# Will this change to a Trainium2 kernel pass its check?

The kernel runs 3 model parts in a row (tinyllama, hgrn, minicpm2) on the 8 cores of one Trainium2 chip. It is written with Tile and Bass and kept as a source tree under src/, which a build step joins into one file. The check builds it, runs it in the instruction-level simulator with the race detector on, and compares the outputs with a reference. The source before the change passes.

## The change

~~~diff
--- a/src/schedule.py
+++ b/src/schedule.py
@@ -85,18 +85,14 @@
     wave = t_ffn.gate_up(kit, 1).wave_steps(4)
     steps.run(wave[:1])
     h_enter.fold_gain(kit)
-    steps.run(wave[1:3])
-    t_ffn.close(kit, 0)
-    h_enter.send(kit, 0)
-    steps.run(wave[3:])
+    steps.run(wave[1:])
     push(h_ffn.down_loads(kit))
-    h_enter.send_sums(kit, 0)
     t_ffn.down(kit, 1)
-    send_mix = project(kit, 0)[1]
-    t_ffn.close(kit, 1)
-    h_enter.send(kit, 1)
-    send_mix()
-    h_enter.send_sums(kit, 1)
+    for c in range(COUNT):
+        t_ffn.close(kit, c)
+        h_enter.send(kit, c)
+        h_enter.send_sums(kit, c)
+    project(kit, 0)[1]()
     mark, send_mix = project(kit, 1)
     send_mix()
     push(m_qkv.loads(kit) + m_oproj.loads(kit) + m_ffn.loads(kit, "gate"), after=mark)
~~~

## Review

The diff moves t_ffn.close, h_enter.send and h_enter.send_sums for chunk 0 after t_ffn.down for chunk 1 and moves project(kit, 0) behind both chunks. This read of src/schedule.py asks how the names used around the hunk are imported.

~~~text
$ cat -n src/schedule.py | sed -n '1,80p'
1	from src.common import boxes, consts, outputs, steps, workspace
2	from src.common.arena import Arena
3	from src.common.banks import Banks
4	from src.common.chunks import COUNT
5	from src.common.evac import Evac
6	from src.common.exchange import Line
7	from src.common.kit import Kit
8	from src.common.outputs import Outputs
9	from src.common.stream import Stream
10	from src.common.types import PE, POOL
11	from src.hgrn import enter as h_enter
12	from src.hgrn import ffn as h_ffn
13	from src.hgrn import oproj as h_oproj
14	from src.hgrn import plan as h_plan
15	from src.hgrn import project as h_project
16	from src.hgrn import vectors as h_vectors
17	from src.minicpm2 import attention as m_attention
18	from src.minicpm2 import cache as m_cache
19	from src.minicpm2 import close as m_close
20	from src.minicpm2 import ffn as m_ffn
21	from src.minicpm2 import oproj as m_oproj
22	from src.minicpm2 import plan as m_plan
23	from src.minicpm2 import qkv as m_qkv
24	from src.minicpm2 import setup as m_setup
25	from src.tinyllama import attention as t_attention
26	from src.tinyllama import embed as t_embed
27	from src.tinyllama import ffn as t_ffn
28	from src.tinyllama import oproj as t_oproj
29	from src.tinyllama import plan as t_plan
30	from src.tinyllama import qkv as t_qkv
31	from src.tinyllama import vectors as t_vectors
32	def run(tc, ins, outs):
33	    plan = [*consts.PLAN, *workspace.PLAN, *boxes.PLAN, *outputs.PLAN, *t_plan.PLAN, *h_plan.PLAN, *m_plan.PLAN]
34	    with tc.sbuf_pool(name="arena", bufs=1) as sbuf, tc.psum_pool(name="banks", bufs=1) as psum:
35	        arena = Arena(sbuf, plan)
36	        mail = boxes.Boxes(arena)
37	        kit = Kit(tc, tc.nc, ins, outs, arena, Banks(psum), Stream(tc), mail, Line(tc, mail.all()))
38	        with tc.manual_schedule(engines={PE, POOL}):
39	            first_loads(kit)
40	            first_layer(kit)
41	            third_layer(kit, second_layer(kit))
42	def first_loads(kit):
43	    push = kit.stream.push
44	    push(t_embed.loads(kit))
45	    kit.start()
46	    push(t_embed.small_loads(kit) + t_qkv.loads(kit))
47	    kit.find_core()
48	    push(t_oproj.loads(kit))
49	def vectors(kit):
50	    t_vectors.add(kit)
51	    h_vectors.add(kit)
52	    m_setup.vectors(kit)
53	    return kit.vectors.loads()
54	def first_layer(kit):
55	    push = kit.stream.push
56	    t_qkv.double_key(kit)
57	    t_embed.run(kit)
58	    t_qkv.run(kit)
59	    loads = t_ffn.loads(kit)
60	    push(vectors(kit) + m_cache.key_loads(kit) + loads[:4])
61	    t_attention.start(kit)
62	    t_attention.scores(kit, 1)
63	    t_attention.scores(kit, 0)
64	    t_attention.mix(kit, 1)
65	    t_attention.scores(kit, 2)
66	    t_attention.mix(kit, 0)
67	    t_oproj.send(kit, 0)
68	    t_attention.mix(kit, 2)
69	    t_oproj.send(kit, 1)
70	    kit.vectors.finish()
71	    h_project.biases(kit)
72	    m_setup.matrices(kit)
73	    evac = Evac(kit.nc)
74	    m_cache.turn_keys(kit, evac, range(0, 6))
75	    for c in range(COUNT):
76	        t_oproj.run(kit, c)
77	    m_cache.turn_keys(kit, evac, range(6, 12))
78	    wave = t_ffn.gate_up(kit, 0).wave_steps(4)
79	    mark = wave[0]()
80	    push(loads[4:] + t_ffn.down_loads(kit) + h_project.loads(kit) + h_oproj.loads(kit) + h_ffn.loads(kit), after=mark)
~~~

The lines stop at 80 and show that chunk 0 of t_ffn.gate_up begins in first_layer and that the layers run inside manual_schedule for PE and POOL (line 38), but not the hunk itself. This read asks what runs from line 81 on, before and after the hunk.

~~~text
$ cat -n src/schedule.py | sed -n '80,150p'
80	    push(loads[4:] + t_ffn.down_loads(kit) + h_project.loads(kit) + h_oproj.loads(kit) + h_ffn.loads(kit), after=mark)
81	    steps.run(wave[1:])
82	    t_ffn.down(kit, 0)
83	def second_layer(kit):
84	    push = kit.stream.push
85	    wave = t_ffn.gate_up(kit, 1).wave_steps(4)
86	    steps.run(wave[:1])
87	    h_enter.fold_gain(kit)
88	    steps.run(wave[1:3])
89	    t_ffn.close(kit, 0)
90	    h_enter.send(kit, 0)
91	    steps.run(wave[3:])
92	    push(h_ffn.down_loads(kit))
93	    h_enter.send_sums(kit, 0)
94	    t_ffn.down(kit, 1)
95	    send_mix = project(kit, 0)[1]
96	    t_ffn.close(kit, 1)
97	    h_enter.send(kit, 1)
98	    send_mix()
99	    h_enter.send_sums(kit, 1)
100	    mark, send_mix = project(kit, 1)
101	    send_mix()
102	    push(m_qkv.loads(kit) + m_oproj.loads(kit) + m_ffn.loads(kit, "gate"), after=mark)
103	    for c in range(COUNT):
104	        h_oproj.run(kit, c)
105	    behind, ahead = (h_ffn.gate_up(kit, c) for c in range(COUNT))
106	    behind.held = True
107	    up = ahead.steps()
108	    push(m_cache.value_loads(kit), after=up[0]())
109	    m_setup.blanks(kit)
110	    steps.run(up[1:])
111	    steps.run(behind.steps()[:2])
112	    rest = h_ffn.down(kit, 0).steps()
113	    steps.run(h_ffn.down(kit, 1).steps())
114	    with kit.tc.issue_after(m_qkv.enter(kit).ins):
115	        m_qkv.double(kit)
116	        steps.run(behind.steps()[2:])
117	    behind.send()
118	    return rest
119	def project(kit, c):
120	    groups = h_project.steps(kit, c)
121	    first = groups[0]()
122	    kept = outputs.keep(kit, c, kit.kept["h_in"][c][0])
123	    steps.run(groups[1:])
124	    return first, lambda: h_oproj.send(kit, c, after=kept)
125	def third_layer(kit, rest):
126	    done = Outputs(kit)
127	    tok = done.turn(1, kit.kept["h_y"][1])
128	    mark = m_qkv.run(kit)
129	    kit.stream.push(m_ffn.loads(kit, "up") + m_ffn.down_loads(kit), after=mark)
130	    done.store(1, tok, kit.outs[1], after=mark)
131	    m_attention.scores(kit, meanwhile=lambda: outputs.store_kept(kit, 0, kit.outs[0]))
132	    m_attention.mix(kit)
133	    m_oproj.run(kit, meanwhile=lambda: steps.run(rest))
134	    m_ffn.run(kit, meanwhile=lambda: last_stores(kit, done))
135	    m_close.run(kit)
136	def last_stores(kit, done):
137	    done.store(0, done.turn(0, kit.kept["h_y"][0]), kit.outs[1])
138	    outputs.store_kept(kit, 1, kit.outs[0])
~~~

The import at line 11 places h_enter in src/hgrn/enter.py, whose send and send_sums the hunk moves, while fold_gain keeps its place after wave[:1]. This read asks which tiles, mail boxes and engines those functions use, and in what order per chunk.

~~~text
$ cat -n src/hgrn/enter.py | sed -n '1,70p'
1	from src.common import norms
2	from src.common.exchange import ROWS
3	from src.common.types import ACT
4	from src.hgrn.config import KT
5	def fold_gain(kit):
6	    w, gain = kit.kept["h_w_yuf"].tiles[0], kit.vectors.cols_of("h_g_a", KT)
7	    for k in range(KT):
8	        kit.nc.gpsimd.tensor_scalar_mul(w[:, k, :], w[:, k, :], gain[:, k : k + 1])
9	def send(kit, c):
10	    y, sq = kit.kept["t_y"][c], kit.take(f"h_sq0{c}")
11	    kit.nc.scalar.activation(sq[:], y[:], ACT.Square)
12	    y_all = kit.boxes.next(c)
13	    kit.line.gather(y_all, y[:])
14	    kit.kept["h_ready"] = (y_all, sq)
15	def send_sums(kit, c):
16	    (y_all, sq), ss = kit.kept.pop("h_ready"), kit.take(f"h_ss0{c}")
17	    norms.square_sums(kit, [sq[:, j, :] for j in range(2)], ss[:])
18	    ss_all = kit.boxes.next_row(c)
19	    kit.line.gather(ss_all, ss[:], ROWS)
20	    kit.kept.setdefault("h_in", []).append((y_all, ss_all))
~~~

The import at line 27 places t_ffn in src/tinyllama/ffn.py, and the diff moves its close for chunk 0 behind its down for chunk 1. This read asks which tiles gate_up, down and close use and whether chunk 0 and chunk 1 share any.

~~~text
$ cat -n src/tinyllama/ffn.py | sed -n '1,70p'
1	from src.common import glu, norms
2	from src.common.stream import Load, strips
3	from src.common.types import CORES, P
4	from src.common.weights import Weights, rows, zipped
5	from src.tinyllama.config import D, GU_PARTS, HID, HID_TILES, KT, REPEATED
6	STRIPS = 4
7	def loads(kit):
8	    kit.kept["t_w_gu"] = pair = [Weights(kit, f"t_w_{name}", KT, GU_PARTS) for name in ("gate", "up")]
9	    return zipped(*[w.loads((0, rows(kit.ins[f"tinyllama_w_{name}"])), count=2) for w, name in zip(pair, ("gate", "up"))])
10	def down_loads(kit):
11	    kit.kept["t_w_down"] = w = Weights(kit, "t_w_down", len(HID_TILES), len(HID_TILES))
12	    src, last = kit.ins["tinyllama_w_down"], w.tiles[-1]
13	    kit.nc.gpsimd.memset(last[0:REPEATED], 0.0)
14	    loads = [Load(tile, strips(tile[:, 0, :], src[lo : lo + P, :], STRIPS)) for tile, lo in zip(w.tiles, HID_TILES[:-1])]
15	    return loads + [Load(last, strips(last[REPEATED:P, 0, :], src[HID - P + REPEATED : HID, :], STRIPS))]
16	def gate_up(kit, c):
17	    gx_all, ss_all = kit.kept["t_feed"][c]
18	    rstd, hid = kit.take(f"t_rstd{c}"), kit.take(f"t_hid{c}")
19	    factors = norms.Factors(kit, ss_all, f"t_rstd_col{c}", rstd, D)
20	    feed = [(2 * r + j, gx_all[:, r, j, :]) for r in range(CORES) for j in range(2)]
21	    kit.kept.setdefault("t_hid", []).append(hid)
22	    return glu.GateUp(kit, feed, kit.kept["t_w_gu"], HID_TILES, factors, hid)
23	def down(kit, c):
24	    part, got = kit.boxes.spare(c), kit.boxes.next(c)
25	    glu.parts(kit, f"parts{c}", kit.kept["t_hid"][c], kit.kept["t_w_down"], part)
26	    kit.line.scatter(got, part)
27	    kit.kept.setdefault("t_got", []).append(got)
28	def close(kit, c):
29	    y = kit.take(f"t_y{c}")
30	    kit.kept.setdefault("t_y", []).append(y)
31	    return glu.close(kit, kit.kept["t_got"][c], kit.kept["t_x1"][c][:], y[:])
~~~

The change moves boxes.next(0) of send behind boxes.spare(1) and boxes.next(1) of t_ffn.down (ffn.py lines 23-27, enter.py line 12); lines 5-20 showed no bank there. Hazards open so far: a box reused while a gather or scatter still fills it, tiles h_sq00 and t_y0 placed over live ones, and banks of square_sums. Boxes come from src.common.boxes (schedule.py lines 1 and 36): which boxes does each chunk rotate through?

~~~text
$ cat -n src/common/boxes.py | sed -n '1,60p'
1	from src.common.arena import Buf, each
2	from src.common.chunks import BLOCK, COUNT, STARTS, T, TOKENS, WIDTHS
3	from src.common.types import BF16, CORES, P
4	HID_TILES = 4
5	PLAN = [
6	    *[b for i in range(2) for b in each(f"box{i}", (P, CORES, 2, T), BF16, "start", "end")],
7	    *[b for i in range(2) for b in each(f"row_box{i}", (CORES, 2, T), BF16, "start", "end")],
8	    Buf("hid_box", (P, CORES * HID_TILES * TOKENS), BF16, "start", "end"),
9	]
10	class Boxes:
11	    def __init__(self, arena):
12	        self.wide = [[arena.take(f"box{i}{c}") for i in range(2)] for c in range(COUNT)]
13	        self.rows = [[arena.take(f"row_box{i}{c}") for i in range(2)] for c in range(COUNT)]
14	        self.hid = arena.take("hid_box")
15	        self.turn, self.row_turn = [0] * COUNT, [0] * COUNT
16	    def all(self):
17	        pairs = [box for kind in (self.wide, self.rows) for pair in kind for box in pair]
18	        return [box[:] for box in (*pairs, self.hid)]
19	    def next(self, c, width=None, parts=2):
20	        box = self.wide[c][self.turn[c] % 2]
21	        self.turn[c] += 1
22	        width = width or WIDTHS[c]
23	        flat = box[:].rearrange("p r j t -> p (r j t)")
24	        return flat[:, 0 : CORES * parts * width].rearrange("p (r j t) -> p r j t", r=CORES, j=parts)
25	    def next_row(self, c):
26	        box = self.rows[c][self.row_turn[c] % 2]
27	        self.row_turn[c] += 1
28	        return box[:]
29	    def outputs(self):
30	        flat = self.hidden(COUNT - 1)[0:BLOCK].rearrange("p r i t -> p (r i t)")
31	        n = CORES * 2 * P
32	        spare = self.wide[COUNT - 1][self.turn[COUNT - 1] % 2]
33	        places = [flat[:, i : i + n] for i in range(0, flat.shape[1], n)] + [spare[0:BLOCK].rearrange("p r j t -> p (r j t)")]
34	        return [x.rearrange("p (r f) -> p r f", r=CORES) for x in places]
35	    def spare(self, c):
36	        n = CORES * 2
37	        return self.hid[:, n * STARTS[c] : n * (STARTS[c] + WIDTHS[c])].rearrange("p (r j t) -> p r j t", r=CORES, j=2)
38	    def hidden(self, c):
39	        n = CORES * HID_TILES
40	        return self.hid[:, n * STARTS[c] : n * (STARTS[c] + WIDTHS[c])].rearrange("p (r i t) -> p r i t", r=CORES, i=HID_TILES)
~~~

The lines of ffn.py and enter.py hand box, gather and scatter to kit.line, which schedule.py line 37 builds from Line of src.common.exchange. This read asks which semaphores gather and scatter use.

~~~text
$ cat -n src/common/exchange.py | sed -n '1,80p'
1	from src.common.stream import SYNC
2	from src.common.types import CORES
3	CHIP = [list(range(CORES))]
4	MOVES = 48
5	SPREAD = "R p j t -> S p R j t"
6	DEAL = "R p S j t -> S p R j t"
7	ROWS = "R p d t -> S (R p) d t"
8	class Line:
9	    def __init__(self, tc, boxes):
10	        self.tc = tc
11	        with tc.collective(replica_groups=CHIP, shared_outs=boxes, sems=MOVES, stream="line") as self.cc:
12	            self.cc.wait_entry_barrier(synchronizes=boxes)
13	            self.free = list(self.cc.sems)
14	    def gather(self, dst, src, pattern=SPREAD, after=None):
15	        self._move(dst, src, after, repeat=pattern)
16	    def scatter(self, dst, src, pattern=DEAL):
17	        self._move(dst, src, None, rearrange=pattern)
18	    def _move(self, dst, src, after, **form):
19	        sem = self.free.pop(0)
20	        inc = self.cc.remote_dma_broadcast_einops(dst, src, remote_sem=sem, **form)
21	        if after is not None:
22	            self.tc.add_manual_dep(self.cc.last_trigger.ins, after.ins.name, SYNC, reason="leave the DMA engines to the others")
23	        self.cc.wait_inc(sem, inc, acquire=[dst])
~~~

The lines of enter.py and ffn.py take tiles h_sq0, h_ss0, t_y and t_hid, and ffn.py calls glu.parts. This grep over src asks which lifetimes those tiles have in the arena, and where parts, square_sums and the banks are defined.

~~~text
$ grep -rnE 'h_sq0|h_ss0|t_y\b|t_y\{|t_y[01]|t_hid|t_x1|parts|square_sums|h_in\b|h_rstd|Banks|banks\.' src
src/minicpm2/close.py:3:from src.minicpm2.oproj import add_parts
src/minicpm2/close.py:7:    add_parts(kit, kit.kept.pop("m_last_all"), kit.kept.pop("m_x1")[:], y[:])
src/minicpm2/oproj.py:21:    return add_parts(kit, got, kit.kept["m_x"], x1[:])
src/minicpm2/oproj.py:22:def add_parts(kit, got, x, out):
src/schedule.py:3:from src.common.banks import Banks
src/schedule.py:37:        kit = Kit(tc, tc.nc, ins, outs, arena, Banks(psum), Stream(tc), mail, Line(tc, mail.all()))
src/schedule.py:122:    kept = outputs.keep(kit, c, kit.kept["h_in"][c][0])
src/common/kit.py:31:        return self.banks.take(ring, shape, **kw)
src/common/banks.py:4:class Banks:
src/common/weights.py:4:def part_sizes(n, parts):
src/common/weights.py:5:    return [(n * i // parts, n * (i + 1) // parts) for i in range(parts)]
src/common/weights.py:8:def bufs(name, k, n, parts, born, dies, p=P):
src/common/weights.py:9:    ends = [dies] * parts if isinstance(dies, str) else dies
src/common/weights.py:10:    return [Buf(f"{name}.{i}", (p, b - a, n), BF16, born, ends[i]) for i, (a, b) in enumerate(part_sizes(k, parts))]
src/common/weights.py:12:    def __init__(self, kit, name, k, parts, tiles=None):
src/common/weights.py:13:        self.ranges = part_sizes(k, parts)
src/common/weights.py:14:        self.tiles = tiles or [kit.take(f"{name}.{i}") for i in range(parts)]
src/common/boxes.py:19:    def next(self, c, width=None, parts=2):
src/common/boxes.py:24:        return flat[:, 0 : CORES * parts * width].rearrange("p (r j t) -> p r j t", r=CORES, j=parts)
src/common/glu.py:10:    def wave_steps(self, parts):
src/common/glu.py:11:        return [*[lambda n=n: self.wave(n, parts) for n in range(parts)], self.settle]
src/common/glu.py:12:    def wave(self, n, parts):
src/common/glu.py:17:        lo, hi = len(self.feed) * n // parts, len(self.feed) * (n + 1) // parts
src/common/glu.py:60:def parts(kit, name, hid, w_down, part):
src/common/pipeline.py:8:        ring = [self.banks.take("acc", shape) for _ in range(BANKS)]
src/common/pipeline.py:16:            for i, (parts, dst) in enumerate(groups):
src/common/pipeline.py:20:                for view, pairs in parts:
src/common/norms.py:18:def square_sums(kit, squares, row):
src/common/norms.py:29:        kit, (n, parts) = self.kit, self.col.shape
src/common/norms.py:30:        ps = kit.bank("tr", [n, parts])
src/common/norms.py:32:        for i in range(parts):
src/common/norms.py:42:    n, _, parts = halves.shape
src/common/norms.py:43:    ps = kit.bank("tr", [P, parts * n])
src/common/norms.py:44:    for i in range(parts):
src/tinyllama/plan.py:32:    *each("t_x1", (P, 2, T), F32, "t_mix", "h_project"),
src/tinyllama/plan.py:40:    *each("t_hid", (P, len(HID_TILES), T), BF16, "t_ffn", "h_project"),
src/tinyllama/plan.py:41:    *each("t_y", (P, 2, T), BF16, "t_ffn", "m_close"),
src/tinyllama/ffn.py:18:    rstd, hid = kit.take(f"t_rstd{c}"), kit.take(f"t_hid{c}")
src/tinyllama/ffn.py:21:    kit.kept.setdefault("t_hid", []).append(hid)
src/tinyllama/ffn.py:25:    glu.parts(kit, f"parts{c}", kit.kept["t_hid"][c], kit.kept["t_w_down"], part)
(63 lines in all)
~~~

The grep, cut at 40 of 63 lines, gave t_hid and t_x1 lifetimes to h_project (plan.py lines 32 and 40) but not the h_sq0 tiles; next and next_row (boxes.py lines 19-28) rotate per chunk, so each chunk's next order is unchanged, and exchange.py line 19 gives each move its own semaphore. Open: banks, square_sums, arena, POOL order. The grep named Banks in banks.py: how do its rings share banks?

~~~text
$ cat -n src/common/banks.py | sed -n '1,40p'
1	from concourse import mybir
2	BANK_BYTES = 2048
3	RINGS = {"acc": (0, 1, 2, 3, 4, 5), "wide": (0, 2, 4), "tr": (6, 7)}
4	class Banks:
5	    def __init__(self, pool):
6	        self.pool, self.turn, self.count = pool, dict.fromkeys(RINGS, 0), 0
7	    def take(self, ring, shape, dtype=mybir.dt.float32):
8	        bank = RINGS[ring][self.turn[ring] % len(RINGS[ring])]
9	        self.turn[ring] += 1
10	        self.count += 1
11	        return self.pool.tile(list(shape), dtype, name=f"{ring}{self.count}", offset=bank * BANK_BYTES)
~~~

Banks.take turns through fixed banks per ring, and acc and wide share banks 0, 2 and 4 (banks.py lines 3-11), so the order of takes sets which bank each tile gets. The grep placed wave_steps, settle and parts in src/common/glu.py lines 10-60. Which banks do gate_up, parts and close hold, and until which step?

~~~text
$ cat -n src/common/glu.py | sed -n '1,80p'
1	from src.common.matmul import accumulate
2	from src.common.types import ACT, P
3	class GateUp:
4	    def __init__(self, kit, feed, weights, tiles, factors, hid, box=None):
5	        self.kit, self.feed, self.weights, self.tiles, self.factors, self.hid = kit, feed, weights, tiles, factors, hid
6	        self.box = box
7	        self.waiting, self.held = [], False
8	    def steps(self):
9	        return [lambda i=i: self.tile(i) for i in range(len(self.tiles))]
10	    def wave_steps(self, parts):
11	        return [*[lambda n=n: self.wave(n, parts) for n in range(parts)], self.settle]
12	    def wave(self, n, parts):
13	        nc, t = self.kit.nc, self.hid.shape[-1]
14	        if n == 0:
15	            self.banks = [self.kit.bank("acc", [P, 2, t]) for _ in self.tiles]
16	            self.factors.sums()
17	        lo, hi = len(self.feed) * n // parts, len(self.feed) * (n + 1) // parts
18	        done = []
19	        for ps, first in zip(self.banks, self.tiles):
20	            for at, (k, x) in enumerate(self.feed[lo:hi], lo):
21	                for half, w in enumerate(self.weights):
22	                    last = at == len(self.feed) - 1
23	                    done.append(nc.tensor.matmul(ps[:, half, :], w.at(k, first, P), x, start=at == half == 0, stop=last, skip_group_check=True))
24	        if n == 0:
25	            self.factors.spread()
26	        return done[0]
27	    def settle(self):
28	        late = None
29	        for i, ps in enumerate(self.banks):
30	            now = self.halves(i, ps)
31	            late and late()
32	            late = now
33	        late()
34	    def tile(self, i):
35	        nc, lo, t = self.kit.nc, self.tiles[i], self.hid.shape[-1]
36	        if i == 0:
37	            self.factors.sums()
38	        ps = self.kit.bank("acc", [P, 2, t])
39	        for half, w in enumerate(self.weights):
40	            done = accumulate(nc, ps[:, half, :], [(w.at(k, lo, P), x) for k, x in self.feed])
41	        if i == 0:
42	            self.factors.spread()
43	        self.halves(i, ps)()
44	        return done
45	    def send(self):
46	        while self.waiting:
47	            i = self.waiting.pop(0)
48	            self.kit.line.gather(self.box[:, :, i : i + 2, :], self.hid[:, i : i + 2, :])
49	    def halves(self, i, ps):
50	        nc, t = self.kit.nc, self.hid.shape[-1]
51	        both, act = self.kit.glu_work(t)
52	        nc.vector.tensor_mul(both[:], ps[:], self.factors.out[:].unsqueeze(1).to_broadcast([P, 2, t]))
53	        nc.scalar.activation(act[:], both[:, 0, :], ACT.Silu)
54	        def join():
55	            self.made = nc.vector.tensor_mul(self.hid[:, i, :], act[:], both[:, 1, :])
56	            if self.box is not None and i % 2:
57	                self.waiting.append(i - 1)
58	                self.held or self.send()
59	        return join
60	def parts(kit, name, hid, w_down, part):
61	    tiles = range(hid.shape[1])
62	    def group(s):
63	        cols = [(2 * s + j) * P for j in range(2)]
64	        return [(lambda bank, j=j: bank[:, j, :], [(w_down.at(i, col, P), hid[:, i, :]) for i in tiles]) for j, col in enumerate(cols)]
65	    groups = [(group(s), part[:, s]) for s in range(part.shape[1])]
66	    kit.pipeline.run(name, groups, [P, 2, hid.shape[-1]], [hid, *w_down.tiles], kit.boxes.hid)
67	def close(kit, got, x1, out):
68	    nc = kit.nc
69	    ps = kit.bank("tr", list(x1.shape))
70	    for r in range(got.shape[1]):
71	        nc.tensor.matmul(ps[:].rearrange("p j t -> p (j t)"), kit.consts.ident[:], got[:, r].rearrange("p j t -> p (j t)"), start=r == 0, stop=r == got.shape[1] - 1)
72	    return nc.vector.tensor_add(out, ps[:], x1)
73	class Down:
74	    def __init__(self, kit, box, w_down, tiles, x1, out):
75	        self.kit, self.box, self.w, self.tiles, self.x1, self.out = kit, box, w_down, tiles, x1, out
76	        self.arrived = {}
77	    def steps(self):
78	        pairs = range(0, len(self.tiles), 2)
79	        return [*[lambda i=i: self.pair(i) for i in pairs], self.leave]
80	    def pair(self, first):
~~~

glu.py lines 14-17 hold one acc bank per hidden tile from wave 0 to settle (27-33), close takes a tr bank (69), and parts passes the work to kit.pipeline.run with kit.boxes.hid (66). The grep put a ring of acc banks in src/common/pipeline.py line 8. With close 0 no longer before the run of chunk 1, what semaphores, engines and waits does this pipeline use?

~~~text
$ cat -n src/common/pipeline.py | sed -n '1,70p'
1	BANKS = 4
2	class Pipeline:
3	    def __init__(self, tc, banks):
4	        self.tc, self.nc, self.banks = tc, tc.nc, banks
5	        self.filled, self.by_dve, self.by_act = (tc.alloc_semaphore(f"pipe_{name}") for name in ("filled", "dve", "act"))
6	    def run(self, name, groups, shape, reads, out):
7	        nc = self.nc
8	        ring = [self.banks.take("acc", shape) for _ in range(BANKS)]
9	        n = len(groups)
10	        done = {
11	            (self.filled, n): [t[:] for t in reads],
12	            (self.by_dve, (n + 1) // 2): [out[:], *[b[:] for b in ring[0::2]]],
13	            (self.by_act, n // 2): [out[:], *[b[:] for b in ring[1::2]]],
14	        }
15	        with self.tc.tile_critical(name=name, done=done):
16	            for i, (parts, dst) in enumerate(groups):
17	                bank, emptied = ring[i % BANKS], self.by_act if i % 2 else self.by_dve
18	                if i >= BANKS:
19	                    nc.tensor.wait_ge(emptied, (i - BANKS) // 2 + 1)
20	                for view, pairs in parts:
21	                    for k, (lhsT, rhs) in enumerate(pairs):
22	                        last = nc.tensor.matmul(view(bank), lhsT, rhs, start=k == 0, stop=k == len(pairs) - 1)
23	                last.then_inc(self.filled, 1)
24	                if i % 2:
25	                    nc.scalar.wait_ge(self.filled, i + 1)
26	                    nc.scalar.copy(dst, bank[:]).then_inc(emptied, 1)
27	                else:
28	                    nc.vector.wait_ge(self.filled, i + 1)
29	                    nc.vector.tensor_copy(dst, bank[:]).then_inc(emptied, 1)
~~~

Pipeline lines 5-29 keep three semaphores for every run, take four acc banks and count from one each time (19, 25, 28); the two parts runs of t_ffn.down stay in order, but close and square_sums no longer lie between. Whether the acc turn shifts depends on square_sums, which the grep put in src/common/norms.py line 18. Which ring do square_sums and Factors take, and are banks held past return?

~~~text
$ cat -n src/common/norms.py | sed -n '1,60p'
1	from src.common.types import ACT, ALU, P
2	EPS = 1e-6
3	def token_factors(kit, x, junks, out, width):
4	    nc = kit.nc
5	    for j, tile in enumerate(x):
6	        if j % 2 == 0:
7	            nc.scalar.activation(junks[0], tile[:], ACT.Square, accum_out=out[:, j : j + 1])
8	        else:
9	            nc.vector.scalar_tensor_tensor(junks[1], tile[:], 1.0, tile[:], ALU.mult, ALU.mult, accum_out=out[:, j : j + 1])
10	    finish(kit, out, out, 1.0 / width)
11	def finish(kit, out, sums, scale):
12	    nc = kit.nc
13	    nc.vector.tensor_scalar(out, sums, scale, EPS, ALU.mult, ALU.add)
14	    nc.gpsimd.tensor_tensor(out, out, kit.consts.minus_half[0 : out.shape[0]].to_broadcast(list(out.shape)), ALU.pow)
15	def split(kit, value, out):
16	    kit.nc.vector.tensor_copy(out[:, 0], value)
17	    kit.nc.vector.tensor_sub(out[:, 1], value, out[:, 0])
18	def square_sums(kit, squares, row):
19	    nc = kit.nc
20	    ps = kit.bank("tr", [1, row.shape[-1]])
21	    for i, sq in enumerate(squares):
22	        nc.tensor.matmul(ps[:], kit.consts.ones_col[0 : sq.shape[0], :], sq, start=i == 0, stop=i == len(squares) - 1)
23	    split(kit, ps[:], row)
24	class Factors:
25	    def __init__(self, kit, sums, name, out, width):
26	        self.kit, self.part_sums, self.out, self.width = kit, sums, out, width
27	        self.col, self.halves = kit.take(name), kit.take(f"{name}_split")
28	    def sums(self):
29	        kit, (n, parts) = self.kit, self.col.shape
30	        ps = kit.bank("tr", [n, parts])
31	        senders = self.part_sums.shape[0]
32	        for i in range(parts):
33	            for half in range(2):
34	                lhsT = self.part_sums[:, half, i * n : (i + 1) * n]
35	                kit.nc.tensor.matmul(ps[:, i : i + 1], lhsT, kit.consts.ones_col[0:senders, :], start=half == 0, stop=half == 1)
36	        finish(kit, self.col[:], ps[:], 1.0 / self.width)
37	        split(kit, self.col[:], self.halves)
38	    def spread(self):
39	        spread(self.kit, self.halves, self.out[:])
40	def spread(kit, halves, out):
41	    nc = kit.nc
42	    n, _, parts = halves.shape
43	    ps = kit.bank("tr", [P, parts * n])
44	    for i in range(parts):
45	        for half in range(2):
46	            lhsT = halves[:, half, i : i + 1].to_broadcast([n, P])
47	            nc.tensor.matmul(ps[:, i * n : (i + 1) * n], lhsT, kit.consts.ident[0:n, 0:n], start=half == 0, stop=half == 1)
48	    nc.scalar.copy(out, ps[:])
~~~

square_sums and Factors take tr, not acc (norms.py lines 20, 30, 43), and each reads its bank before returning (23, 36, 48). Still open is the arena: chunk 0's send now follows the push of h_ffn.down_loads, and t_x1 and the box are read later. How do born and dies place h_sq0, h_ss0, t_x1, t_y and h_w_down? Whether tile_critical resets the semaphores stays open.

~~~text
$ grep -rnE 'h_sq0|h_ss0|"h_w_down|"t_w_down|"t_hid"|"t_x1"|"t_y"|born|dies|PHASES|def take|offset' src
src/common/kit.py:28:    def take(self, name):
src/common/arena.py:14:    born: str
src/common/arena.py:15:    dies: str
src/common/arena.py:23:        return INDEX[self.born] <= INDEX[other.dies] and INDEX[other.born] <= INDEX[self.dies]
src/common/arena.py:24:def each(name, shape, dtype, born, dies):
src/common/arena.py:25:    return [Buf(f"{name}{c}", fill(shape, c), dtype, born, dies) for c in range(COUNT)]
src/common/arena.py:26:def split_col(name, born, dies):
src/common/arena.py:27:    out = each(name, (BLOCK, H), mybir.dt.float32, born, dies)
src/common/arena.py:28:    return out + [Buf(f"{name}{c}_split", fill((BLOCK, 2, H), c), mybir.dt.bfloat16, born, dies) for c in range(COUNT)]
src/common/arena.py:42:    order = sorted(bufs, key=lambda b: (b.bytes < SMALL, INDEX[b.born] - INDEX[b.dies], -b.bytes))
src/common/arena.py:62:    def take(self, name):
src/common/arena.py:64:        return self.pool.tile(list(b.shape), b.dtype, name=name, offset=self.at[name])
src/common/arena.py:67:        return self.pool.tile(list(b.shape), b.dtype, name=name, offset=self.at[name])
src/common/arena.py:68:    def take_chunks(self, name, count):
src/common/banks.py:7:    def take(self, ring, shape, dtype=mybir.dt.float32):
src/common/banks.py:11:        return self.pool.tile(list(shape), dtype, name=f"{ring}{self.count}", offset=bank * BANK_BYTES)
src/common/weights.py:8:def bufs(name, k, n, parts, born, dies, p=P):
src/common/weights.py:9:    ends = [dies] * parts if isinstance(dies, str) else dies
src/common/weights.py:10:    return [Buf(f"{name}.{i}", (p, b - a, n), BF16, born, ends[i]) for i, (a, b) in enumerate(part_sizes(k, parts))]
src/common/workspace.py:12:    def take(self):
src/tinyllama/plan.py:32:    *each("t_x1", (P, 2, T), F32, "t_mix", "h_project"),
src/tinyllama/plan.py:39:    *weights.bufs("t_w_down", len(HID_TILES), D, len(HID_TILES), "start", "h_project"),
src/tinyllama/plan.py:40:    *each("t_hid", (P, len(HID_TILES), T), BF16, "t_ffn", "h_project"),
src/tinyllama/plan.py:41:    *each("t_y", (P, 2, T), BF16, "t_ffn", "m_close"),
src/tinyllama/ffn.py:11:    kit.kept["t_w_down"] = w = Weights(kit, "t_w_down", len(HID_TILES), len(HID_TILES))
src/tinyllama/ffn.py:21:    kit.kept.setdefault("t_hid", []).append(hid)
src/tinyllama/ffn.py:25:    glu.parts(kit, f"parts{c}", kit.kept["t_hid"][c], kit.kept["t_w_down"], part)
src/tinyllama/ffn.py:30:    kit.kept.setdefault("t_y", []).append(y)
src/tinyllama/ffn.py:31:    return glu.close(kit, kit.kept["t_got"][c], kit.kept["t_x1"][c][:], y[:])
src/tinyllama/oproj.py:37:    kit.kept.setdefault("t_x1", []).append(x1)
src/build.py:89:            self.edits.append((n.lineno, n.col_offset, n.end_col_offset, new))
src/build.py:95:                self.edit(n.lineno, n.col_offset, n.id, new)
src/build.py:103:                        self.edits.append((a.lineno, a.col_offset, a.end_col_offset, f"{a.name} as {self.prefix}{short}"))
src/build.py:105:                        self.edits.append((a.lineno, a.col_offset, a.end_col_offset, f"{a.name}, {short} as {self.prefix}{short}"))
src/build.py:108:            self.edits.append((n.lineno, n.col_offset, n.end_col_offset, "global " + ", ".join(self.prefix + x for x in n.names)))
src/build.py:112:            self.edit(n.lineno, line.index(n.name.encode(), line.index(b"class " if isinstance(n, ast.ClassDef) else b"def ", n.col_offset) + 4), n.name, self.prefix + n.name)
src/hgrn/plan.py:12:    *weights.bufs("h_w_down", CORES * len(HID_TILES), OWN, 1, "t_wave3", "m_mix"),
src/hgrn/plan.py:14:    *each("h_sq0", (P, 2, T), BF16, "t_wave0", "h_mix"),
src/hgrn/plan.py:15:    *each("h_ss0", (1, 2, T), BF16, "t_wave0", "h_mix"),
src/hgrn/enter.py:10:    y, sq = kit.kept["t_y"][c], kit.take(f"h_sq0{c}")
(45 lines in all)
~~~

The grep showed phases: t_x1 and t_hid die at h_project, h_sq0 and h_ss0 live from t_wave0 to h_mix, and h_w_down is born at t_wave3 (tinyllama/plan.py 32, 40; hgrn/plan.py 12-15), so late closes and sends likely stay in their own bytes. The phase order was not shown, nor whether tile_critical resets the semaphores. Does the changed kernel pass the check?

## Verdict

1. The change runs t_ffn.down(1) before close(0), send(0) and send_sums(0), and project(0) after both chunks.
2. Boxes: turn and row_turn are kept per chunk (boxes.py 19-28), and each chunk keeps its sequence down, send, send_sums, oproj send, so it gets the same boxes. close(0) reads the box of down(0), while down(1) fills a box of chunk 1. The spare parts of hid_box start at n * STARTS[c], with n = CORES * 2 (35-37).
3. Remote overwrite: per chunk, send follows close, which reads the scatter. Each move has its own semaphore (exchange.py 19).
4. Names: h_ready holds one pair, set by send and popped by send_sums before the next chunk; h_in still grows 0, 1 (enter.py 14-20).
5. Banks: close, square_sums and Factors take tr (glu.py 69, norms.py 20, 30, 43) and read it before returning, so the acc turn is unmoved. The acc banks of gate_up 1 are read by settle before down(1) (glu.py 27-33), before and after the change.
6. Arena: by declared phases t_x1, h_sq0 and h_ss0 likely overlap h_w_down in time and so get separate bytes (arena.py 23).
7. The risk that weighs most stays open: Pipeline counts from one in every run on shared semaphores (pipeline.py 19-29), and whether tile_critical resets them was not read. The two runs stay in order, as in the source before the change, which passes, so it likely holds. The code of h_project.steps, which project calls, was not read either.

Forecast: passes.

## The check

~~~text
tile_stack_tinyllama_hgrn_minicpm2.py: 47 modules, 1578 lines
Relative error of output 0 in the simulator: 4.787e-03
Relative error of output 1 in the simulator: 6.377e-03
Relative error of output 2 in the simulator: 6.126e-03
1 passed
~~~

## What the pass rests on

The run passed: one test, errors 4.787e-03 to 6.377e-03. The choice that weighs most is likely the box per chunk in Boxes.next (boxes.py lines 12 and 20): scatter 1 now comes before close 0 reads its box. A break that tests this puts chunk 1 in chunk 0's box, which needs the widths. What do the imports at boxes.py line 2 set for WIDTHS, STARTS and T?

~~~text
$ grep -rnE . src/common/chunks.py
1:TOKENS = 384
2:WIDTHS = (256, 128)
3:STARTS = (0, 256)
4:COUNT = len(WIDTHS)
5:WIDEST = max(WIDTHS)
6:BLOCK = 128
7:BLOCKS = tuple(w // BLOCK for w in WIDTHS)
8:T, H = "t", "h"
9:def fill(shape, c):
10:    return tuple({T: WIDTHS[c], H: BLOCKS[c]}.get(n, n) for n in shape)
11:def overlap(lo, hi):
12:    for c, start in enumerate(STARTS):
13:        a, b = max(lo, start), min(hi, start + WIDTHS[c])
14:        if a < b:
15:            yield c, a - start, b - start, a - lo
~~~

Chunk 0 is 256 tokens wide and chunk 1 is 128 (chunks.py line 2), so chunk 1's box view fits into chunk 0's box and the slots of different senders overlap there. Whether a second move into the same box waits for the first decides the failure. exchange.py lines 20-23 use cc.wait_inc and remote_dma_broadcast_einops; where does lib/concourse/tile.py define them?

~~~text
$ grep -rnE 'def wait_inc|def remote_dma_broadcast_einops|acquire=|def wait_entry_barrier|def _remote' lib/concourse/tile.py
(library or docs, not printed)
~~~

The grep pointed in lib/concourse/tile.py to wait_inc at line 727 and to the notes on acquire at lines 629 and 651. This read takes lines 727 to 803: does a second move into the same box wait for the first one?

~~~text
$ cat -n lib/concourse/tile.py | sed -n '727,803p'
(library or docs, not printed)
~~~

The same grep pointed in lib/concourse/tile.py to the block's notes around lines 629 to 681. This read asks what those notes say of reusing a destination while other cores may still write or read it, since the break depends on that.

~~~text
$ cat -n lib/concourse/tile.py | sed -n '622,700p'
(library or docs, not printed)
~~~

Likely a box shared by both scatters has no order between senders. Does the kernel fail when the scatter of chunk 1 lands in the box of chunk 0 before close 0 has read it?

Boxes gives each chunk its own pair. The change sends scatter 1 before close 0 reads the box of scatter 0, so this is what keeps the two apart. With scatter 1 aimed at that chunk 0 box, the slot of worker 2 for chunk 1 (flat 256 to 511, from 8 cores, 2 parts, 128 tokens) lies in the slot of worker 1 for chunk 0 (0 to 511, from 256 tokens). Nothing read orders these two senders' writes on the receiver, so the race detector should object.

~~~diff
--- a/src/tinyllama/ffn.py
+++ b/src/tinyllama/ffn.py
@@ -22,6 +22,9 @@
     return glu.GateUp(kit, feed, kit.kept["t_w_gu"], HID_TILES, factors, hid)
 def down(kit, c):
     part, got = kit.boxes.spare(c), kit.boxes.next(c)
+    if c:
+        kit.boxes.turn[0] -= 1
+        got = kit.boxes.next(0, part.shape[-1])
     glu.parts(kit, f"parts{c}", kit.kept["t_hid"][c], kit.kept["t_w_down"], part)
     kit.line.scatter(got, part)
     kit.kept.setdefault("t_got", []).append(got)
~~~

Likely a data race: the build should accept the kernel, and the simulator should stop with RaceCondition on a chunk 0 box (box00 or box10), where remote writes of scatter 1 meet unordered writes of scatter 0 from another core.

~~~text
tile_stack_tinyllama_hgrn_minicpm2.py: 47 modules, 1581 lines
E   concourse.bass_interp.WorkerRaceCondition: Worker process crashed during simulation: 1 (exit code 1), 3 (exit code 1), 4 (exit code 1), 5 (exit code 1), 6 (exit code 1), 7 (exit code 1), 8 (exit code 1)
E   Worker 1 raised bass_rust.RaceCondition: Multi-core race on box00_100: prior op issued by core 0, current op issued by core 1 (detected on core 0)
E   WRITE(box00_100) without proper synchronization with prior op WRITE(box00_100) that updates collective_6_88 to 2, but this WRITE only waited on collective_6_88 >= 0.
E   Prior Instruction I-1394 :  PL RemoteDMABroadcastHostgenTriggerAnt wait:S[DVE_88]>=108 out=[dt.bfloat16@box00_100_set:[[4096, 128], [1, 4096]]] in=[dt.bfloat16@hid_box_108_set:[[12288, 128], [1, 4096]]] contiguous_bytes=1024 remote_sem=131 remote_sem_name=collective_6_88 local_sem_update=SyncUpdate(sync_type='semaphore', id=184, ant_name='DMAHOSTGEN3_88', update_mode='sem-add-imm', update_value=16, update_reg=None) src_stride_d=1024 src_stride_i=262144 src_stride_j=0 dst_stride_s=1024 dst_stride_i=262144 dst_stride_j=0 dim_i=128 dim_j=1 dst_shared=False cce=0 cce_dtype=0 replica_group_size=8 port_peer_only=False  layer=timed_kernel
E   Current Instruction I-1781 :  PL RemoteDMABroadcastHostgenTriggerAnt wait:S[DVE_88]>=123 out=[dt.bfloat16@box00_100_set:[[4096, 128], [1, 2048]]] in=[dt.bfloat16@hid_box_108_set+4096:[[12288, 128], [1, 2048]]] contiguous_bytes=512 remote_sem=132 remote_sem_name=collective_7_88 local_sem_update=SyncUpdate(sync_type='semaphore', id=176, ant_name='DMAHOSTGEN0_88', update_mode='sem-add-imm', update_value=16, update_reg=None) src_stride_d=512 src_stride_i=262144 src_stride_j=0 dst_stride_s=512 dst_stride_i=262144 dst_stride_j=0 dim_i=128 dim_j=1 dst_shared=False cce=0 cce_dtype=0 replica_group_size=8 port_peer_only=False  layer=timed_kernel
E   Prior WRITE AP: PhysicalAccessPattern(ap=[[4096, 128], [1, 512]], offset=0, dtype=dt.bfloat16, dynamic_ap_info=None, memref='box00_100', memsetref='box00_100_set', shape_register=None, bass_ap=None)
E   Current WRITE AP: PhysicalAccessPattern(ap=[[4096, 128], [1, 256]], offset=256, dtype=dt.bfloat16, dynamic_ap_info=None, memref='box00_100', memsetref='box00_100_set', shape_register=None, bass_ap=None)
E   Shadow view of prior WRITE:454
E   Shadow view of current WRITE:578
E   Prior Instruction Traceback:
E     File "test_sim_stack_tinyllama_hgrn_minicpm2.py", line 1161, in test_tile_stack_tinyllama_hgrn_minicpm2
E       _rtest()
E     File "test_sim_stack_tinyllama_hgrn_minicpm2.py", line 867, in test_tile_stack_tinyllama_hgrn_minicpm2
E       _ret = tile_stack_tinyllama_hgrn_minicpm2_kernel(tc, ins, outs)
E     File "src/main.py:8, in tile_stack_tinyllama_hgrn_minicpm2_kernel
E       schedule__run(tc, ins, outs)
E     File "src/schedule.py:40, in schedule__run
E       schedule__first_layer(kit)
E     File "src/schedule.py:82, in schedule__first_layer
E       tinyllama_ffn__down(kit, 0)
E     File "src/tinyllama/ffn.py:29, in tinyllama_ffn__down
E       kit.line.scatter(got, part)
E     File "src/common/exchange.py:17, in scatter
E       self._move(dst, src, None, rearrange=pattern)
E     File "src/common/exchange.py:20, in _move
E       inc = self.cc.remote_dma_broadcast_einops(dst, src, remote_sem=sem, **form)
E     File "concourse/tile.py", line 989, in remote_dma_broadcast_einops
E     File "concourse/bass.py", line 830, in remote_dma_broadcast_einops
E   Current Instruction Traceback:
E     File "test_sim_stack_tinyllama_hgrn_minicpm2.py", line 1161, in test_tile_stack_tinyllama_hgrn_minicpm2
E       _rtest()
E     File "test_sim_stack_tinyllama_hgrn_minicpm2.py", line 867, in test_tile_stack_tinyllama_hgrn_minicpm2
E       _ret = tile_stack_tinyllama_hgrn_minicpm2_kernel(tc, ins, outs)
E     File "src/main.py:8, in tile_stack_tinyllama_hgrn_minicpm2_kernel
E       schedule__run(tc, ins, outs)
E     File "src/schedule.py:41, in schedule__run
E       schedule__third_layer(kit, schedule__second_layer(kit))
E     File "src/schedule.py:90, in schedule__second_layer
...
E       trigger = self.tc.nc.gpsimd.remote_dma_broadcast_einops(
E     File "concourse/bass.py", line 830, in remote_dma_broadcast_einops
E   (The other workers' errors are in this exception's `raised`, and on stderr.)
1 failed
~~~

## Why

In program order the change puts scatter 1 ahead of t_ffn.close for chunk 0, which reads the box of scatter 0. In src/common/boxes.py, Boxes.next picks from self.wide[c] by self.turn[c], so the two scatters land in different boxes, and each chunk keeps its own sequence of boxes. The changed kernel passed. With scatter 1 aimed at chunk 0's box, the run ended in RaceCondition on box00: core 1's write at offset 256, 256 elements long in each partition, met core 0's earlier write at offset 0, 512 long. That shows two senders' writes colliding; it does not isolate close's read, the banks, the arena or the pipeline semaphores. In these runs, the two chunks' scatters held in boxes of their own and raced between senders when they shared one.

Read before the verdict: src/schedule.py:1-80, src/schedule.py:80-150, src/hgrn/enter.py:1-70, src/tinyllama/ffn.py:1-70, src/common/boxes.py:1-60, src/common/exchange.py:1-80, src/common/banks.py:1-40, src/common/glu.py:1-80, src/common/pipeline.py:1-70, src/common/norms.py:1-60.
